# Will this change to a Trainium2 kernel pass its check?

The kernel runs 3 model parts in a row (dcn, ernie, nllbd) on the 8 cores of one Trainium2 chip. It is written with Tile and Bass and kept as a source tree under src/, which a build step joins into one file. The check builds it, runs it in the instruction-level simulator with the race detector on, and compares the outputs with a reference. The source before the change passes.

## The change

~~~diff
--- a/src/common/stream.py
+++ b/src/common/stream.py
@@ -2,9 +2,20 @@
 from concourse import mybir
 from src.common.spmd import span
 SLOT = 4 * 1024
-def fetch(tc, engine, sem, moves, tiles):
+PIECE, DEPTH = 2048, 3
+def pieces(dst, src):
+    rows, width = dst.shape[1], 2 * math.prod(dst.shape[2:])
+    n = max(1, PIECE // width)
+    for at in range(0, rows, n):
+        to = min(at + n, rows)
+        yield dst[:, at:to], src[:, at:to]
+def fetch(tc, engine, sem, moves, tiles, recent=None):
     with tc.tile_critical(done={(sem, 16 * len(moves)): tiles}):
-        for dst, src in moves:
+        for i, (dst, src) in enumerate(moves):
+            if recent is not None and i >= DEPTH:
+                engine.wait_ge(sem, 16 * (i - DEPTH + 1))
+            elif recent is not None and i < len(recent):
+                engine.wait_ge(*recent[i])
             engine.dma_start(out=dst, in_=src).then_inc(sem, 16)
 class Load:
     def __init__(self, name, shape, parts):
@@ -14,7 +25,7 @@
     def __init__(self, tc, pool, base, slots, engine):
         self.tc, self.pool, self.base, self.n, self.engine = tc, pool, base, slots, engine
         self.sems = [tc.alloc_semaphore(f"slot{i}") for i in range(slots)]
-        self.loads, self.cursor = [], 0
+        self.loads, self.cursor, self.recent, self.total = [], 0, [], {}
         self.owner = [None] * slots
         self.tiles, self.at = {}, {}
     def take(self, load):
@@ -28,8 +39,12 @@
         self.at[load.name] = at
         return self.tiles[load.name]
     def issue(self, load, tile):
-        moves = [(view(tile), src) for view, src in load.parts]
-        fetch(self.tc, self.engine, self.sems[self.at[load.name]], moves, [tile])
+        moves = [piece for view, src in load.parts for piece in pieces(view(tile), src)]
+        sem = self.sems[self.at[load.name]]
+        fetch(self.tc, self.engine, sem, moves, [tile], self.recent)
+        before = self.total.get(self.at[load.name], 0)
+        self.total[self.at[load.name]] = before + 16 * len(moves)
+        self.recent = (self.recent + [(sem, before + 16 * (i + 1)) for i in range(len(moves))])[-DEPTH:]
     def follow(self, loads):
         self.loads += loads
         self.pump()
~~~

## Review

The change splits each load into pieces and makes the issuing engine wait on slot semaphores inside fetch. Where in src/ are fetch, the class with issue, and the slot semaphores used?

~~~text
$ grep -rnE 'fetch\(|stream|Load\(|\.issue\(|\.follow\(|\.take\(|\.pump\(|\.sems|alloc_semaphore' src
src/ernie/tables.py:4:from src.common.stream import fetch as fetch_group
src/ernie/tables.py:9:def fetch(k, core, engine):
src/ernie/tables.py:20:    fetch_group(k.tc, engine, k.tc.alloc_semaphore("ernie_tables"), moves, [n, tq])
src/ernie/mlp.py:10:    weights = [strided(k.stream.get("ernie." + w)[:], c.MT) for w in ("gate", "up")]
src/ernie/mlp.py:27:    w = k.stream.get("ernie.down")[:].rearrange("p k (b c m) -> p b k m c", b=2, m=c.KT)
src/ernie/plan.py:2:from src.common.stream import Load, halves, packed
src/ernie/plan.py:63:    out = [Load("ernie.kv", (2, 2, c.KT, c.DIM), kv), *halves("ernie.q", core, w["q"], c.HALF)]
src/ernie/plan.py:68:    out.append(Load("ernie.o", (2 * c.HEADS, c.HALF), heads))
src/ernie/plan.py:71:        out.append(Load("ernie." + n, (2 * c.KT, c.HIDDEN), parts))
src/ernie/plan.py:72:    return out + [Load("ernie.down", (c.MT, 1024), [(lambda t: t[:], packed(w["down"], c.MT))])]
src/ernie/qkv.py:22:        w = k.stream.get("ernie.kv")[:, half].rearrange("p m k c -> p k m c")
src/ernie/qkv.py:25:        w = blocked(k.stream.get(f"ernie.q.{half}")[:])
src/ernie/qkv.py:38:    k.stream.release("ernie.kv")
src/ernie/qkv.py:46:    k.stream.release("ernie.q.0", "ernie.q.1")
src/ernie/oproj.py:8:    w = strided(k.stream.get("ernie.o")[:], c.KT)
src/nllbd/proj.py:10:    return k.stream.get("nllbd." + load)[:, plan.SMALL[load].index(name)]
src/nllbd/layer.py:15:    k.stream.release("nllbd.small")
src/nllbd/layer.py:19:    proj.output(k, 2, k.stream.get("nllbd.down")[:].rearrange("p r b n -> p (r b) n"), hidden, "b_down", x2, out, banks[1], fill)
src/nllbd/layer.py:20:    k.stream.release("nllbd.down")
src/nllbd/tables.py:3:from src.common.stream import fetch as fetch_group
src/nllbd/tables.py:8:def fetch(k, engine):
src/nllbd/tables.py:16:    fetch_group(k.tc, engine, k.tc.alloc_semaphore("nllbd_tables"), moves, [rows, tq])
src/nllbd/mlp.py:6:    w, hid = k.stream.get("nllbd.up"), k.new("nllbd.hid")
src/nllbd/mlp.py:11:    k.stream.release("nllbd.up")
src/nllbd/plan.py:2:from src.common.stream import Load, packed
src/nllbd/plan.py:57:        return Load("nllbd." + load, (len(parts), 8, 128), parts)
src/nllbd/plan.py:58:    up = Load("nllbd.up", (8, c.HIDDEN), [(lambda t: t[:], rows["up"])])
src/nllbd/plan.py:59:    down = Load("nllbd.down", (8, 4, 128), [(lambda t, r=r: t[:, r], rows["down"][:, r]) for r in range(8)])
src/nllbd/memory.py:2:from src.common import stream
src/nllbd/memory.py:6:def fetch(k, engine):
src/nllbd/memory.py:9:    stream.fetch(k.tc, engine, k.tc.alloc_semaphore("nllbd_mem"), [move], [n])
src/schedule.py:8:from src.common.stream import SLOT, Stream
src/schedule.py:53:        load.fetch(k, load.tiles(k), me, nc.sync)
src/schedule.py:54:        k.stream = Stream(tc, k.arena.sbuf_pool, k.arena.where["ring"], RING, nc.sync)
src/schedule.py:55:        k.stream.follow(dcn_plan.loads(ins, me))
src/schedule.py:56:        ernie_tables.fetch(k, me, nc.sync)
src/schedule.py:57:        nllbd_tables.fetch(k, nc.sync)
src/schedule.py:71:        k.stream.release("nllbd.memory")
src/schedule.py:96:    k.stream.hold(k["dcn.x2o"])
src/schedule.py:98:    k.stream.follow(ernie[:3])
(67 lines in all)
~~~

The grep placed Stream and its ring in src/schedule.py lines 54 and 55 on nc.sync, and loads in the plan.py files. What does the unchanged stream.py do in take, issue, pump and release?

~~~text
$ cat -n src/common/stream.py | sed -n '1,80p'
1	import math
2	from concourse import mybir
3	from src.common.spmd import span
4	SLOT = 4 * 1024
5	def fetch(tc, engine, sem, moves, tiles):
6	    with tc.tile_critical(done={(sem, 16 * len(moves)): tiles}):
7	        for dst, src in moves:
8	            engine.dma_start(out=dst, in_=src).then_inc(sem, 16)
9	class Load:
10	    def __init__(self, name, shape, parts):
11	        self.name, self.shape, self.parts = name, shape, parts
12	        self.slots = -(-2 * math.prod(shape) // SLOT)
13	class Stream:
14	    def __init__(self, tc, pool, base, slots, engine):
15	        self.tc, self.pool, self.base, self.n, self.engine = tc, pool, base, slots, engine
16	        self.sems = [tc.alloc_semaphore(f"slot{i}") for i in range(slots)]
17	        self.loads, self.cursor = [], 0
18	        self.owner = [None] * slots
19	        self.tiles, self.at = {}, {}
20	    def take(self, load):
21	        at = self.cursor if self.cursor + load.slots <= self.n else 0
22	        if any(self.owner[at : at + load.slots]):
23	            return None
24	        self.owner[at : at + load.slots] = [load.name] * load.slots
25	        self.cursor = (at + load.slots) % self.n
26	        name, dtype = "w_" + load.name.replace(".", "_"), mybir.dt.bfloat16
27	        self.tiles[load.name] = self.pool.tile([128, *load.shape], dtype, name=name, offset=self.base + at * SLOT)
28	        self.at[load.name] = at
29	        return self.tiles[load.name]
30	    def issue(self, load, tile):
31	        moves = [(view(tile), src) for view, src in load.parts]
32	        fetch(self.tc, self.engine, self.sems[self.at[load.name]], moves, [tile])
33	    def follow(self, loads):
34	        self.loads += loads
35	        self.pump()
36	    def pump(self):
37	        while self.loads and (tile := self.take(self.loads[0])) is not None:
38	            self.issue(self.loads.pop(0), tile)
39	    def hold(self, tile):
40	        self.engine.keepalive_nop([self.engine.lower_ap(tile[:])])
41	    def get(self, name):
42	        assert name in self.tiles, f"{name} is not loaded: the ring is too small or out of order"
43	        return self.tiles[name]
44	    def both(self, name):
45	        return self.get(name + ".0"), self.get(name + ".1")
46	    def release(self, *names):
47	        for name in names:
48	            assert name in self.owner, name
49	            self.owner = [None if o == name else o for o in self.owner]
50	        self.pump()
51	def packed(w, n):
52	    return w.rearrange("(p k) c -> p k c", k=n)
53	def halves(name, core, w, half):
54	    n = half // 128
55	    for i, start in enumerate(core.halves(half)):
56	        yield Load(f"{name}.{i}", (n, w.shape[1]), [(lambda t: t[:], packed(w[span(start, half), :], n))])
~~~

The grep named src/schedule.py as the place where the ring is made. Which loads, releases and other uses of nc.sync does the schedule hold, and in what order?

~~~text
$ cat -n src/schedule.py | sed -n '1,80p'
1	from contextlib import ExitStack
2	from concourse import mybir
3	from src.common import consts, norms
4	from src.common.arena import Arena
5	from src.common.exchange import Exchange
6	from src.common.kernel import Kernel
7	from src.common.spmd import Core
8	from src.common.stream import SLOT, Stream
9	from src.dcn import config as dcn_config
10	from src.dcn import cross, deep, load, norm
11	from src.dcn import out as dcn_out
12	from src.dcn import plan as dcn_plan
13	from src.ernie import attention, mlp, oproj, qkv
14	from src.ernie import config as ernie_config
15	from src.ernie import out as ernie_out
16	from src.ernie import plan as ernie_plan
17	from src.ernie import tables as ernie_tables
18	from src.nllbd import config as nllbd_config
19	from src.nllbd import inputs, layer, memory
20	from src.nllbd import plan as nllbd_plan
21	from src.nllbd import tables as nllbd_tables
22	BF16 = mybir.dt.bfloat16
23	ET = mybir.EngineType
24	STAGES = [
25	    *("dcn.load", "dcn.c0", "dcn.d1", "dcn.c1", "dcn.d2", "dcn.d3", "ernie.qkv"),
26	    *("early.attn", "early.mlp", "nllbd.mem", "nllbd.run", "late.attn", "late.mlp"),
27	]
28	BESIDE = {
29	    "late.attn": {"early.attn", "early.mlp", "nllbd.mem", "nllbd.run"},
30	    "late.mlp": {"early.mlp", "nllbd.mem", "nllbd.run"},
31	}
32	RING = 27
33	def buffers():
34	    ring = [("ring", (128, RING * SLOT // 2), BF16, STAGES[0], STAGES[-1])]
35	    fixed = [(n, s, d, STAGES[0], STAGES[-1]) for n, s, d in consts.BUFFERS]
36	    return ring + fixed + dcn_plan.BUFFERS + ernie_plan.BUFFERS + nllbd_plan.BUFFERS
37	def shards():
38	    return dcn_config.shards() | ernie_config.shards() | nllbd_config.shards()
39	def run(tc, ins, outs):
40	    nc = tc.nc
41	    k = Kernel(tc, ins, outs)
42	    with ExitStack() as stack:
43	        k.arena = Arena(tc, STAGES, buffers(), BESIDE)
44	        k.arena.open(stack)
45	        k.y0 = nc.dram_tensor("y0_rank0", [1024, 1024], BF16)
46	        k.y1 = nc.dram_tensor("y1_rank0", [768, 1024], BF16)
47	        landing = dcn_plan.SHARED + ernie_plan.SHARED + nllbd_plan.SHARED
48	        for name in landing:
49	            k.new(name)
50	        shared = [k[n][:] for n in landing] + [k.y0[:, :], k.y1[:, :]]
51	        me = Core(nc.sync)
52	        load.vectors(k, nc.scalar)
53	        load.fetch(k, load.tiles(k), me, nc.sync)
54	        k.stream = Stream(tc, k.arena.sbuf_pool, k.arena.where["ring"], RING, nc.sync)
55	        k.stream.follow(dcn_plan.loads(ins, me))
56	        ernie_tables.fetch(k, me, nc.sync)
57	        nllbd_tables.fetch(k, nc.sync)
58	        consts.build(k)
59	        k.exchange = stack.enter_context(Exchange(tc, sems=48, shared=shared))
60	        norms.load_tables(k)
61	        stages(k, me)
62	def stages(k, me):
63	    with k.tc.manual_schedule(engines={ET.PE, ET.Activation, ET.DVE, ET.Pool, ET.SP}):
64	        first_layer(k, me)
65	        early, late = ernie_config.EARLY, ernie_config.LATE
66	        qkv.own(k)
67	        qkv.peer(k)
68	        k.nllbd_vec.cast()
69	        nllbd_tables.mask(k)
70	        steps(memory.run(k, [6, 7]))
71	        k.stream.release("nllbd.memory")
72	        attention.values(k, 0)
73	        rest = other_work(k, late)
74	        fill = lambda gap: steps(rest, FILL.get(gap, 0))
75	        front(k, early, fill)
76	        layer.run(k, [4, 5, 6, 7], fill)
77	        steps(rest)
78	        store(k, 0, [(*k.done0, k.y0[:, :])], k.y0[:, :])
79	        store(k, 1, [(*k.done1, k.y1[:, :]), (*k.done2, k.y1[:, :])], k.y1[:, :])
80	        k.exchange.finish()
~~~

Unchanged fetch has one critical section per load with a done count of 16 per move, on a semaphore that is chosen by first slot and that later loads may share. From schedule.py line 63 the stages run under manual_schedule, with the ring on nc.sync. What do the docs say of critical sections, done counts and manual schedule?

~~~text
$ grep -rnE 'tile_critical|done=|manual_schedule' docs
(library or docs, not printed)
~~~

The grep pointed to section text in docs/trainium-docs/programming-models/02-tile.md lines 118 to 176, which says done values count from section entry. Are waits written inside a body also relative?

~~~text
$ cat -n docs/trainium-docs/programming-models/02-tile.md | sed -n '114,180p'
(library or docs, not printed)
~~~

The stream gives each ring slot one semaphore, and the new waits can stand while three transfers are in flight on it. What do the docs say on semaphore races, on intermediate counts and on order of increments of transfers?

~~~text
$ grep -rnE '[Ss]emaphore race|different increments|race detector|increments? .*(order|mix|partial)|in-flight|in flight' docs
(library or docs, not printed)
~~~

The page on sections says Tile adds the entry count to a body's waits on a listed semaphore. The docs grep pointed to docs/trainium-docs/engines/05-dma-engines.md lines 131 to 152. Which intermediate counts on a shared semaphore are ordered?

~~~text
$ cat -n docs/trainium-docs/engines/05-dma-engines.md | sed -n '126,166p'
(library or docs, not printed)
~~~

The docs grep did not quote the race detector's rule for semaphores. Which files of the libraries describe semaphore races and the waits they flag?

~~~text
$ grep -rnE '[Ss]emaphore ?[Rr]ace|SemRace|SemaphoreRace|race_detect|RaceDetect' lib/concourse
(library or docs, not printed)
~~~

The first grep showed the ernie loads at lines 63 to 72 of src/ernie/plan.py. What parts and shapes do they have, for the split along the second dimension?

~~~text
$ cat -n src/ernie/plan.py | sed -n '1,75p'
1	from concourse import mybir
2	from src.common.stream import Load, halves, packed
3	from src.common.spmd import span
4	from src.ernie import config as c
5	F32, BF16 = mybir.dt.float32, mybir.dt.bfloat16
6	BOTH = (128, 2 * c.KT, c.TOK)
7	QKV, ATTN = "ernie.qkv", "late.attn"
8	BUFFERS = [
9	    ("ernie.vec.raw", (128, 16), BF16, "dcn.load", "dcn.d3"),
10	    ("ernie.vec.cols", (128, 16), F32, "dcn.load", "late.mlp"),
11	    ("ernie.tab.n", (c.TILE, 4, c.DIM // 2), BF16, "dcn.load", "dcn.d3"),
12	    ("ernie.tab.d", (c.TILE, 4, c.DIM), BF16, "dcn.load", "dcn.d3"),
13	    ("ernie.tab", (128, 2, c.TOK), BF16, "dcn.load", QKV),
14	    ("ernie.tabr", (128, 2, c.TOK), F32, QKV, QKV),
15	    ("ernie.turn", (128, 128), BF16, "dcn.load", QKV),
16	    ("ernie.tq", (128, 2), F32, "dcn.load", "dcn.d3"),
17	    ("ernie.tk", (128, 4, c.KEYS), F32, "dcn.load", "dcn.d3"),
18	    ("ernie.mask", (128, 2, 4, c.KEYS), BF16, "dcn.load", ATTN),
19	    ("ernie.sq", BOTH, BF16, QKV, QKV),
20	    ("ernie.r", (128, c.TOK), F32, QKV, QKV),
21	    ("ernie.gx", BOTH, BF16, QKV, QKV),
22	    ("ernie.kv", (128, 2, c.TOK), BF16, QKV, "early.attn"),
23	    ("ernie.qs", (128, 2, 2, c.TOK), BF16, QKV, QKV),
24	    ("ernie.rope", (128, 2, 2, 2, c.TOK), BF16, QKV, QKV),
25	    ("ernie.kvall", (128, 4, 2, c.TOK), BF16, "dcn.load", ATTN),
26	    ("ernie.vt", (128, c.KEY_TILES, 4, c.KEYS), BF16, QKV, QKV),
27	    ("ernie.v", (128, c.KEY_TILES, c.DIM), BF16, QKV, ATTN),
28	    ("ernie.q", (128, c.UNITS, c.HEADS, c.ROWS), BF16, QKV, ATTN),
29	    ("ernie.st", (128, c.UNITS, 2), F32, QKV, ATTN),
30	    ("ernie.tops", (128, c.UNITS, 2, 2), F32, QKV, ATTN),
31	]
32	SHARED = ["ernie.kvall"]
33	def part_buffers(part):
34	    n, tiles, name = part.n, part.units[0] // 2 + 1, part.name
35	    block = (128, c.KT, n)
36	    attn, rest = name + ".attn", name + ".mlp"
37	    own = [
38	        ("p", (128, 3, tiles, 128), BF16, attn, attn),
39	        ("pt", (128, 2, tiles, 128), BF16, attn, attn),
40	        ("mo", (128, c.HEADS, n), BF16, attn, rest),
41	        ("x1", block, F32, rest, rest),
42	        ("x1o", block, BF16, rest, rest),
43	        ("gx", (128, 2 * c.KT, 2, n), BF16, rest, rest),
44	        ("sq", (128, 2 * c.KT, 2, n), BF16, rest, rest),
45	        ("r", (128, 2 * n), F32, rest, rest),
46	        ("act", (128, 2, 3, part.group, 2 * n), BF16, rest, rest),
47	        ("hid", (128, c.MT, 2 * n), BF16, rest, rest),
48	        ("part", (128, 2, 2, c.KT, n), BF16, rest, rest),
49	        ("yo", block, BF16, rest, rest),
50	        *((f"out{i}", (rows, c.HALF), BF16, rest, rest) for i, rows in enumerate(part.tiles)),
51	    ]
52	    landing = [("mp", (128, c.HEADS, n), BF16), ("x1p", (128, 3, c.KT, n), BF16), ("pp", (128, 4, c.KT, n), BF16)]
53	    own += [(s, shape, d, "dcn.load", rest) for s, shape, d in landing]
54	    return [(f"{name}.{s}", *spec) for s, *spec in own]
55	BUFFERS += part_buffers(c.EARLY) + part_buffers(c.LATE)
56	SHARED += [f"{p.name}.{s}" for p in (c.EARLY, c.LATE) for s in ("mp", "x1p", "pp")]
57	def loads(ins, core):
58	    w = {n: ins[f"ernie_w_{n}"] for n in ("q", "k", "v", "o", "gate", "up", "down")}
59	    own_first = list(enumerate(core.halves(c.HALF)))
60	    def rows(n, start):
61	        return packed(w[n][span(start, c.HALF), :], c.KT)
62	    kv = [(lambda t, h=h, i=i: t[:, h, i], rows(n, start)) for h, start in own_first for i, n in enumerate(("k", "v"))]
63	    out = [Load("ernie.kv", (2, 2, c.KT, c.DIM), kv), *halves("ernie.q", core, w["q"], c.HALF)]
64	    heads = [
65	        (lambda t, h=h: t[:, h * c.HEADS : (h + 1) * c.HEADS], w["o"][span(start, 1024), :].rearrange("(k p) n -> p k n", p=128))
66	        for h, start in enumerate(core.halves(1024))
67	    ]
68	    out.append(Load("ernie.o", (2 * c.HEADS, c.HALF), heads))
69	    for n in ("gate", "up"):
70	        parts = [(lambda t, h=h: t[:, h * c.KT : (h + 1) * c.KT], rows(n, start)) for h, start in own_first]
71	        out.append(Load("ernie." + n, (2 * c.KT, c.HIDDEN), parts))
72	    return out + [Load("ernie.down", (c.MT, 1024), [(lambda t: t[:], packed(w["down"], c.MT))])]
~~~

Page 05-dma-engines.md says two transfers in flight on one semaphore make an intermediate count ambiguous; the ernie plan shows unsplit parts, with rows 1024 wide in ernie.down. The grep in lib/ pointed to lib/concourse/race_detector.pyi line 42. How does it define SemaphoreRace?

~~~text
$ cat -n lib/concourse/race_detector.pyi | sed -n '1,75p'
(library or docs, not printed)
~~~

The slot sizes of the loads need HALF, KT, HIDDEN and the others. What values do the configs give?

~~~text
$ grep -rnE '^[A-Z_, ]+ ?= |def halves|def span' src
src/ernie/config.py:2:STRIDE = 4
src/ernie/config.py:3:TOK = 192
src/ernie/config.py:4:TILE = 96
src/ernie/config.py:5:HALF = 512
src/ernie/config.py:6:KT = HALF // 128
src/ernie/config.py:7:HEADS = 8
src/ernie/config.py:8:DIM = 128
src/ernie/config.py:9:ROWS = 16
src/ernie/config.py:10:UNITS = TOK // ROWS
src/ernie/config.py:11:KEYS = 32
src/ernie/config.py:12:KEY_TILES = TOK // KEYS
src/ernie/config.py:13:HIDDEN = 768
src/ernie/config.py:14:MT = HIDDEN // 128
src/ernie/config.py:15:SCALE = 0.088388348
src/ernie/config.py:16:EPS = 1e-6
src/ernie/config.py:17:NEG = -(2.0**30)
src/ernie/config.py:26:    def span(self):
src/ernie/config.py:31:EARLY = Part("early", 0, 48, 3, (48,))
src/ernie/config.py:32:LATE = Part("late", 48, 144, 1, (72, 72))
src/ernie/tables.py:8:ALU = mybir.AluOpType
src/ernie/mlp.py:5:ALU = mybir.AluOpType
src/ernie/mlp.py:6:ACT = mybir.ActivationFunctionType
src/ernie/plan.py:6:BOTH = (128, 2 * c.KT, c.TOK)
src/ernie/plan.py:7:QKV, ATTN = "ernie.qkv", "late.attn"
src/ernie/plan.py:8:BUFFERS = [
src/ernie/plan.py:32:SHARED = ["ernie.kvall"]
src/ernie/qkv.py:6:ALU = mybir.AluOpType
src/ernie/qkv.py:7:KV, STAT, Q, ROT = 4, 5, (6, 7, 0, 1), (2, 3)
src/ernie/oproj.py:5:ALU = mybir.AluOpType
src/nllbd/proj.py:6:ACT = mybir.ActivationFunctionType
src/nllbd/proj.py:7:ALU = mybir.AluOpType
src/nllbd/config.py:1:POS = 96
src/nllbd/config.py:2:PART = POS // 2
src/nllbd/config.py:3:KT = 8
src/nllbd/config.py:4:DIM = 64
src/nllbd/config.py:5:HEADS = 2
src/nllbd/config.py:6:OWN = HEADS * DIM
src/nllbd/config.py:7:MEM = 384
src/nllbd/config.py:8:MEM_TILES = MEM // 128
src/nllbd/config.py:9:HIDDEN = 512
(106 lines in all)
~~~

The detector stub names SemaphoreRace without its rule, so the rule for outstanding transfers on one semaphore stays open. Does the interpreter's stub say whether a transfer's 16 counts land at once or per engine?

~~~text
$ grep -rnE 'semaphore.*(land|order|DMA|queue|engine)|DMA.*(increment|semaphore)|increment.*(DMA|land|queue)' lib/concourse/bass_interp_rust.pyi
(library or docs, not printed)
~~~

The stub says at lines 827 to 829 that a packet marked increments_semaphore closes with the increment of its engine, and that this is a transfer's last packet on each ring. The exact rule of SemaphoreRace stays open, and so does whether Tile rebases waits on another section's semaphore. What does the check report?

## Verdict

1. The change splits loads into pieces and lets SP wait for earlier pieces on their slot's semaphore. Before, stream.py lines 5 to 8 held no wait, and done named the full count alone.
2. Semaphore race, the weightiest. ernie.gate has two parts of 4 rows of 768 values (plan.py lines 69 to 71): 1536 bytes a row, 2048 // 1536 = 1 row a piece, 8 moves. At i = 3 SP waits for 16 * (3 - 3 + 1) = 16, counted from the section's entry, while moves 0, 1 and 2 may be in flight on one semaphore. Per 05-dma-engines.md lines 147 to 152, counts land per engine, so several transfers can fill 16. Waits on recent have the same flaw. The detector's rule was not read; it likely fires.
3. Readers: the done count 16 * len(moves) covers every piece. No data race found there.
4. Deadlock by count: 02-tile.md line 157 adds the entry count to waits on a listed semaphore. Inside a load the counts are relative, recent uses absolute totals on semaphores not listed there. If Tile rebased those too, the waits on recent would hang. Open, weighed lower.
5. Deadlock by order: dcn loads are issued before the manual region (schedule.py lines 55 and 63). Open, likely keeps written order.
6. Memory: Load.slots and offsets stay unchanged.

Forecast: semaphore race.

## The check

~~~text
tile_stack_dcn_ernie_nllbd.py: 37 modules, 1405 lines
E   concourse.bass_interp.WorkerRaceCondition: Worker process crashed during simulation: 1 (exit code 1), 2 (exit code 1), 3 (exit code 1), 4 (exit code 1), 5 (exit code 1), 6 (exit code 1), 7 (exit code 1), 8 (exit code 1)
E   Worker 1 raised bass_rust.SemaphoreRace: SP (I-10554) waits for semaphore $102 slot0 >= 16, which can be met by SP (I-147) (incremented it to 16) and also by SP (I-148) (incremented it to 32): on hardware the wait may pass after either.
E   (The other workers' errors are in this exception's `raised`, and on stderr.)
1 failed
~~~

## Finding the cause

The run answered that the detector raises SemaphoreRace on worker 1: SP's I-10554 waits for slot0 >= 16, which I-147 (to 16) and I-148 (to 32) can both meet. The recent wait fits that message. Does the check pass when each wait covers all transfers so far issued on its own semaphore?

The change puts all pieces of a load on one slot semaphore, keeps the counts of the last DEPTH = 3 moves in self.recent, and lets the next load wait for recent[i] in fetch. With two moves in load 0, recent holds (slot0, 16) and (slot0, 32), so the wait before the first move of load 1 asks for 16 while both transfers may be in flight. The line that set it off is engine.wait_ge(*recent[i]); the line engine.wait_ge(sem, 16 * (i - DEPTH + 1)) has the same flaw inside one load. A transfer's counts land per engine, so 16 does not name the first transfer.

~~~diff
--- a/src/common/stream.py
+++ b/src/common/stream.py
@@ -9,13 +9,9 @@
     for at in range(0, rows, n):
         to = min(at + n, rows)
         yield dst[:, at:to], src[:, at:to]
-def fetch(tc, engine, sem, moves, tiles, recent=None):
+def fetch(tc, engine, sem, moves, tiles):
     with tc.tile_critical(done={(sem, 16 * len(moves)): tiles}):
-        for i, (dst, src) in enumerate(moves):
-            if recent is not None and i >= DEPTH:
-                engine.wait_ge(sem, 16 * (i - DEPTH + 1))
-            elif recent is not None and i < len(recent):
-                engine.wait_ge(*recent[i])
+        for dst, src in moves:
             engine.dma_start(out=dst, in_=src).then_inc(sem, 16)
 class Load:
     def __init__(self, name, shape, parts):
@@ -24,8 +20,8 @@
 class Stream:
     def __init__(self, tc, pool, base, slots, engine):
         self.tc, self.pool, self.base, self.n, self.engine = tc, pool, base, slots, engine
-        self.sems = [tc.alloc_semaphore(f"slot{i}") for i in range(slots)]
-        self.loads, self.cursor, self.recent, self.total = [], 0, [], {}
+        self.sems = [tc.alloc_semaphore(f"lane{i}") for i in range(DEPTH)]
+        self.loads, self.cursor, self.moved = [], 0, 0
         self.owner = [None] * slots
         self.tiles, self.at = {}, {}
     def take(self, load):
@@ -40,11 +36,15 @@
         return self.tiles[load.name]
     def issue(self, load, tile):
         moves = [piece for view, src in load.parts for piece in pieces(view(tile), src)]
-        sem = self.sems[self.at[load.name]]
-        fetch(self.tc, self.engine, sem, moves, [tile], self.recent)
-        before = self.total.get(self.at[load.name], 0)
-        self.total[self.at[load.name]] = before + 16 * len(moves)
-        self.recent = (self.recent + [(sem, before + 16 * (i + 1)) for i in range(len(moves))])[-DEPTH:]
+        n = len(moves)
+        lanes = [self.sems[(self.moved + i) % DEPTH] for i in range(DEPTH)]
+        self.moved += n
+        done = {(lanes[i], 16 * len(range(i, n, DEPTH))): [tile] for i in range(min(n, DEPTH))}
+        with self.tc.tile_critical(done=done):
+            for i, (dst, src) in enumerate(moves):
+                if i >= DEPTH:
+                    self.engine.wait_ge(lanes[i % DEPTH], 16 * (i // DEPTH))
+                self.engine.dma_start(out=dst, in_=src).then_inc(lanes[i % DEPTH], 16)
     def follow(self, loads):
         self.loads += loads
         self.pump()
~~~

The check likely passes. Three lane semaphores carry the pieces in turn; each has at most one transfer in flight, since the body waits for its lane's count from entry and Tile makes a lane's first increment wait for the previous section's count. Pieces and a depth of three remain.

~~~text
tile_stack_dcn_ernie_nllbd.py: 37 modules, 1405 lines
Relative error of output 0 in the simulator: 4.282e-03
Relative error of output 1 in the simulator: 5.282e-03
Relative error of output 2 in the simulator: 6.229e-03
1 passed
~~~

The fix was run again with one part left out at a time (lines of the changed kernel):
- src/common/stream.py:12: not needed, the check passes without it.
- src/common/stream.py:14: not needed, the check passes without it.
- src/common/stream.py:27: needed; without it: E   AttributeError: 'common_stream__Stream' object has no attribute 'moved'
- src/common/stream.py:43: needed; without it: E   AttributeError: 'common_stream__Stream' object has no attribute 'recent'

What is left of the fix, which passes:

~~~diff
--- a/src/common/stream.py
+++ b/src/common/stream.py
@@ -24,8 +24,8 @@
 class Stream:
     def __init__(self, tc, pool, base, slots, engine):
         self.tc, self.pool, self.base, self.n, self.engine = tc, pool, base, slots, engine
-        self.sems = [tc.alloc_semaphore(f"slot{i}") for i in range(slots)]
-        self.loads, self.cursor, self.recent, self.total = [], 0, [], {}
+        self.sems = [tc.alloc_semaphore(f"lane{i}") for i in range(DEPTH)]
+        self.loads, self.cursor, self.moved = [], 0, 0
         self.owner = [None] * slots
         self.tiles, self.at = {}, {}
     def take(self, load):
@@ -40,11 +40,15 @@
         return self.tiles[load.name]
     def issue(self, load, tile):
         moves = [piece for view, src in load.parts for piece in pieces(view(tile), src)]
-        sem = self.sems[self.at[load.name]]
-        fetch(self.tc, self.engine, sem, moves, [tile], self.recent)
-        before = self.total.get(self.at[load.name], 0)
-        self.total[self.at[load.name]] = before + 16 * len(moves)
-        self.recent = (self.recent + [(sem, before + 16 * (i + 1)) for i in range(len(moves))])[-DEPTH:]
+        n = len(moves)
+        lanes = [self.sems[(self.moved + i) % DEPTH] for i in range(DEPTH)]
+        self.moved += n
+        done = {(lanes[i], 16 * len(range(i, n, DEPTH))): [tile] for i in range(min(n, DEPTH))}
+        with self.tc.tile_critical(done=done):
+            for i, (dst, src) in enumerate(moves):
+                if i >= DEPTH:
+                    self.engine.wait_ge(lanes[i % DEPTH], 16 * (i // DEPTH))
+                self.engine.dma_start(out=dst, in_=src).then_inc(lanes[i % DEPTH], 16)
     def follow(self, loads):
         self.loads += loads
         self.pump()
~~~

## Why

In src/common/stream.py the change put all pieces of a load on one slot semaphore and let SP wait for counts that only part of the issued pieces would reach. The run raised SemaphoreRace on worker 1: SP's I-10554 waits for slot0 >= 16, which I-147 (to 16) and I-148 (to 32) can both meet. The numbers fit recent[0] after a load of two moves, but the message names no line and no run took out one of the two waits alone. The patched kernel passed: it deals the pieces over three lane semaphores, and each wait in the body asks for all that the section has so far issued on its lane. In these runs a wait for part of the transfers issued on a semaphore failed, while counts covering all that a load had issued on it by then held.

Read before the verdict: src/common/stream.py:1-80, src/schedule.py:1-80, docs/trainium-docs/programming-models/02-tile.md:114-180, docs/trainium-docs/engines/05-dma-engines.md:126-166, src/ernie/plan.py:1-75, lib/concourse/race_detector.pyi:1-75.
